# Will this change to a Trainium2 kernel pass its check?

The kernel runs 3 model parts in a row (dcn, ernie, nllbd) on the 8 cores of one Trainium2 chip. It is written with Tile and Bass and kept as a source tree under src/, which a build step joins into one file. The check builds it, runs it in the instruction-level simulator with the race detector on, and compares the outputs with a reference. The source before the change passes.

## The change

~~~diff
--- a/src/ernie/attention.py
+++ b/src/ernie/attention.py
@@ -16,17 +16,22 @@
         self.banks = scores, turned, mixed
         self.p, self.pt, self.mo = (k.new(f"{part.name}.{n}") for n in ("p", "pt", "mo"))
     def steps(self):
-        pending = None
-        for turn, s in enumerate(self.part.units):
-            now = (s, turn, self.exponents(s, turn, self.scores(s, turn)))
-            if pending:
-                self.mix(*pending)
-            pending = now
+        units = list(enumerate(self.part.units))
+        flight = []
+        for unit in units + [None, None]:
+            if unit:
+                flight.append([*unit, self.exponents(*unit, self.scores(*unit))])
+            out = self.product(*flight[-3][:2]) if len(flight) > 2 and flight[-3] else None
+            if len(flight) > 1 and flight[-2]:
+                self.flip(*flight[-2])
+            if out is not None:
+                self.keep(flight[-3][1], out)
+            if not unit:
+                flight.append(None)
             yield
-        self.mix(*pending)
         self.k.exchange.swap([(self.k[f"{self.part.name}.mp"][:], self.mo[:])])
         yield
-    def scores(self, s, turn):
+    def scores(self, turn, s):
         k, nc, tiles = self.k, self.k.nc, s // 2 + 1
         keys = k["ernie.kvall"][:, :, 0, :].rearrange("p j (t n) -> p t j n", n=c.KEYS)
         rows = k["ernie.q"][:, s].rearrange("p h n -> p (h n)")
@@ -41,24 +46,27 @@
                 nc.tensor.matmul(ps[:, n - 1], lhsT=k.ident[:], rhs=k["ernie.mask"][:, s % 2], start=False, stop=True)
             out.append(ps[:, :n].rearrange("p t j n -> p (t j n)"))
         return out
-    def exponents(self, s, turn, ps):
+    def exponents(self, turn, s, ps):
         p = self.p[:, turn % 3]
         out = [p[:, 4 * i : 4 * i + x.shape[1] // 128].rearrange("p t n -> p (t n)") for i, x in enumerate(ps)]
         softmax.exponents(self.k, ps, out, self.k["ernie.st"][:, s], self.k["ernie.tops"][:, s], c.SCALE)
         return out
-    def mix(self, s, turn, p):
-        k, nc, tiles = self.k, self.k.nc, s // 2 + 1
-        _, turned, mixed = self.banks
+    def flip(self, turn, s, p):
+        k, turned, tiles = self.k, self.banks[1], s // 2 + 1
         softmax.normalize(k, p, k["ernie.st"][:, s], k["ernie.tops"][:, s])
         pt = k.arena.bank(turned[turn % len(turned)], (128, c.KEY_TILES, 128), BF16, name="turn")
         for t in range(tiles):
-            nc.tensor.transpose(pt[:, t, :], self.p[:, turn % 3, t, :], k.ident[:])
-        flipped = self.pt[:, turn % 2, :tiles]
-        nc.scalar.copy(flipped, pt[:, :tiles])
+            k.nc.tensor.transpose(pt[:, t, :], self.p[:, turn % 3, t, :], k.ident[:])
+        k.nc.scalar.copy(self.pt[:, turn % 2, :tiles], pt[:, :tiles])
+    def product(self, turn, s):
+        k, mixed, tiles = self.k, self.banks[2], s // 2 + 1
         out = k.arena.bank(mixed[turn % len(mixed)], (128, 128), F32, name="mix")
         for t in range(tiles):
-            nc.tensor.matmul(out[:], lhsT=k["ernie.v"][:, t, :], rhs=flipped[:, t, :], start=t == 0, stop=t == tiles - 1)
+            w = self.pt[:, turn % 2, t, :]
+            k.nc.tensor.matmul(out[:], lhsT=k["ernie.v"][:, t, :], rhs=w, start=t == 0, stop=t == tiles - 1)
+        return out
+    def keep(self, s, out):
         at = s * c.ROWS - self.part.first
         mo = self.mo[:, :, at : at + c.ROWS]
-        nc.vector.tensor_copy(mo, out[:].rearrange("p (h n) -> p h n", n=c.ROWS))
+        self.k.nc.vector.tensor_copy(mo, out[:].rearrange("p (h n) -> p h n", n=c.ROWS))
 
--- a/src/nllbd/attention.py
+++ b/src/nllbd/attention.py
@@ -16,7 +16,7 @@
         if mask is not None:
             nc.tensor.matmul(s[:], lhsT=k.ident[: c.POS, : c.POS], rhs=mask, start=False, stop=True)
         softmax.exponents(k, [s[:]], [p[:, h, :n]], *_stats(k, step, h), c.SCALE)
-    fill("softmax")
+    fill(f"softmax {step}")
     for h in range(c.HEADS):
         softmax.normalize(k, [p[:, h, :n]], *_stats(k, step, h))
     mixed = k.arena.bank(banks[0], (128, c.POS), F32, name="mix")
--- a/src/nllbd/plan.py
+++ b/src/nllbd/plan.py
@@ -8,16 +8,16 @@
 OWN = ("b_q", "b_k", "b_cq", "b_ck", "b_up")
 BIAS_ROWS = ("b_v", "b_cv", "b_o", "b_co", "b_down")
 ROWS = 8 * len(NORMS) + 4 + 4
-SMALL = ("ck", "cv", "q", "k", "v", "o", "cq", "co")
-MEM, RUN = "nllbd.mem", "nllbd.run"
+SMALL = {"memory": ("ck", "cv"), "small": ("q", "k", "v", "o", "cq", "co")}
+MEM, RUN = "ernie.qkv", "nllbd.run"
 BUFFERS = [
-    ("nllbd.vec.rows", (ROWS, 128), BF16, "dcn.load", MEM),
+    ("nllbd.vec.rows", (ROWS, 128), BF16, "dcn.c1", MEM),
     ("nllbd.vec.cols", (128, ROWS), F32, "dcn.load", RUN),
     ("nllbd.rows", (1, len(BIAS_ROWS), 128), BF16, "dcn.load", RUN),
     ("nllbd.tq", (c.POS, 1), F32, "dcn.load", MEM),
     ("nllbd.tk", (c.POS, c.POS), F32, "dcn.load", MEM),
     ("nllbd.mask", (c.POS, c.POS), BF16, "dcn.load", RUN),
-    ("nllbd.mem.n", (128, c.MEM_TILES, 1024), BF16, "early.attn", MEM),
+    ("nllbd.mem.n", (128, c.MEM_TILES, 1024), BF16, "dcn.c1", MEM),
     ("nllbd.mem.t", (128, c.KT, c.MEM), BF16, MEM, MEM),
     ("nllbd.ck", (128, c.MEM), BF16, MEM, RUN),
     ("nllbd.cv", (128, c.MEM_TILES, c.OWN), BF16, MEM, RUN),
@@ -50,6 +50,8 @@
     w = lambda n: ins["nllbd_w_" + n].rearrange("(k p) n -> p k n", p=128)
     def whole(name, shape):
         return Load("nllbd." + name, shape, [(lambda t: t[:], w(name))])
-    small = [(lambda t, i=i: t[:, i], w(n)) for i, n in enumerate(SMALL)]
-    return [Load("nllbd.small", (8, 8, 128), small), whole("up", (8, c.HIDDEN)), whole("down", (32, 128))]
+    def several(load):
+        parts = [(lambda t, i=i: t[:, i], w(n)) for i, n in enumerate(SMALL[load])]
+        return Load("nllbd." + load, (len(parts), 8, 128), parts)
+    return [several("memory"), several("small"), whole("up", (8, c.HIDDEN)), whole("down", (32, 128))]
 
--- a/src/nllbd/proj.py
+++ b/src/nllbd/proj.py
@@ -6,7 +6,8 @@
 ACT = mybir.ActivationFunctionType
 ALU = mybir.AluOpType
 def small(k, name):
-    return k.stream.get("nllbd.small")[:, plan.SMALL.index(name)]
+    load = next(load for load, names in plan.SMALL.items() if name in names)
+    return k.stream.get("nllbd." + load)[:, plan.SMALL[load].index(name)]
 def heads(k, w, x, bias, out, bank):
     acc = Accumulators(k, [bank], x.shape[2], 1)
     project(k, acc, [0], [(w, 0, x, c.KT)])
--- a/src/schedule.py
+++ b/src/schedule.py
@@ -64,22 +64,21 @@
         early, late = ernie_config.EARLY, ernie_config.LATE
         qkv.own(k)
         qkv.peer(k)
+        k.nllbd_vec.turn(4)
+        nllbd_tables.mask(k)
+        steps(memory.run(k, [6, 7]))
+        k.stream.release("nllbd.memory")
         attention.values(k, 0)
-        memory.fetch(k, k.nc.sync)
-        nllbd_tables.fetch(k, k.nc.sync)
         rest = other_work(k, late)
         fill = lambda gap: steps(rest, FILL.get(gap, 0))
         front(k, early, fill)
-        k.nllbd_vec.turn(5)
-        nllbd_tables.mask(k)
-        steps(memory.run(k, [6, 7]))
         layer.run(k, [4, 5, 6, 7], fill)
         steps(rest)
-        done1 = k.done1
         store(k, 0, [(*k.done0, k.y0[:, :])], k.y0[:, :])
-        store(k, 1, [(*done1, k.y1[:, :]), (*k.done2, k.y1[:, :])], k.y1[:, :])
+        store(k, 1, [(*k.done1, k.y1[:, :]), (*k.done2, k.y1[:, :])], k.y1[:, :])
         k.exchange.finish()
-FILL = {"mo": 4, "x1": 2, "pp": 2, "over": 2, "m0": 5, "y0": 4, "norm c": 1, "m1": 4, "y1": 4, "norm m": 1, "hid": 5, "y2": 4}
+FILL = {"mo": 4, "x1": 2, "pp": 3, "over": 3}
+FILL |= {"m0": 3, "y0": 4, "norm c": 2, "softmax 1": 1, "m1": 5, "y1": 5, "norm m": 2, "hid": 6, "y2": 4}
 def steps(work, n=None):
     for _ in work if n is None else range(n):
         if n is not None:
@@ -94,7 +93,12 @@
     deep.first(k, 1, [4, 5])
     cross.layer(k, 1, [0, 1])
     k.stream.hold(k["dcn.x2o"])
-    k.stream.follow(ernie_plan.loads(k.ins, me) + nllbd_plan.loads(k.ins, me))
+    ernie, nllbd = ernie_plan.loads(k.ins, me), nllbd_plan.loads(k.ins, me)
+    k.stream.follow(ernie[:3])
+    memory.fetch(k, k.nc.sync)
+    k.stream.follow(nllbd[:1] + ernie[3:4])
+    nllbd_tables.fetch(k, k.nc.sync)
+    k.stream.follow(ernie[4:] + nllbd[1:])
     deep.second(k, 0, 2)
     cross.layer(k, 2, [0, 1])
     deep.second(k, 1, 3, lambda: norm.center(k, 6))
~~~

## Review

The change moves loads, memory projection and the ernie attention pipeline. What order do fetches, loads and layers have in src/schedule.py before the change?

~~~text
$ cat -n src/schedule.py | sed -n '1,80p'
1	from contextlib import ExitStack
2	from concourse import mybir
3	from src.common import consts, norms
4	from src.common.arena import Arena
5	from src.common.exchange import Exchange
6	from src.common.kernel import Kernel
7	from src.common.spmd import Core
8	from src.common.stream import SLOT, Stream
9	from src.dcn import config as dcn_config
10	from src.dcn import cross, deep, load, norm
11	from src.dcn import out as dcn_out
12	from src.dcn import plan as dcn_plan
13	from src.ernie import attention, mlp, oproj, qkv
14	from src.ernie import config as ernie_config
15	from src.ernie import out as ernie_out
16	from src.ernie import plan as ernie_plan
17	from src.ernie import tables as ernie_tables
18	from src.nllbd import config as nllbd_config
19	from src.nllbd import inputs, layer, memory
20	from src.nllbd import plan as nllbd_plan
21	from src.nllbd import tables as nllbd_tables
22	BF16 = mybir.dt.bfloat16
23	ET = mybir.EngineType
24	STAGES = [
25	    *("dcn.load", "dcn.c0", "dcn.d1", "dcn.c1", "dcn.d2", "dcn.d3", "ernie.qkv"),
26	    *("early.attn", "early.mlp", "nllbd.mem", "nllbd.run", "late.attn", "late.mlp"),
27	]
28	BESIDE = {
29	    "late.attn": {"early.attn", "early.mlp", "nllbd.mem", "nllbd.run"},
30	    "late.mlp": {"early.mlp", "nllbd.mem", "nllbd.run"},
31	}
32	RING = 27
33	def buffers():
34	    ring = [("ring", (128, RING * SLOT // 2), BF16, STAGES[0], STAGES[-1])]
35	    fixed = [(n, s, d, STAGES[0], STAGES[-1]) for n, s, d in consts.BUFFERS]
36	    return ring + fixed + dcn_plan.BUFFERS + ernie_plan.BUFFERS + nllbd_plan.BUFFERS
37	def shards():
38	    return dcn_config.shards() | ernie_config.shards() | nllbd_config.shards()
39	def run(tc, ins, outs):
40	    nc = tc.nc
41	    k = Kernel(tc, ins, outs)
42	    with ExitStack() as stack:
43	        k.arena = Arena(tc, STAGES, buffers(), BESIDE)
44	        k.arena.open(stack)
45	        k.y0 = nc.dram_tensor("y0_rank0", [1024, 1024], BF16)
46	        k.y1 = nc.dram_tensor("y1_rank0", [768, 1024], BF16)
47	        landing = dcn_plan.SHARED + ernie_plan.SHARED + nllbd_plan.SHARED
48	        for name in landing:
49	            k.new(name)
50	        shared = [k[n][:] for n in landing] + [k.y0[:, :], k.y1[:, :]]
51	        me = Core(nc.sync)
52	        load.vectors(k, nc.scalar)
53	        load.fetch(k, load.tiles(k), me, nc.sync)
54	        k.stream = Stream(tc, k.arena.sbuf_pool, k.arena.where["ring"], RING, nc.sync)
55	        k.stream.follow(dcn_plan.loads(ins, me))
56	        ernie_tables.fetch(k, me, nc.sync)
57	        consts.build(k)
58	        k.exchange = stack.enter_context(Exchange(tc, sems=48, shared=shared))
59	        norms.load_tables(k)
60	        stages(k, me)
61	def stages(k, me):
62	    with k.tc.manual_schedule(engines={ET.PE, ET.Activation, ET.DVE, ET.Pool, ET.SP}):
63	        first_layer(k, me)
64	        early, late = ernie_config.EARLY, ernie_config.LATE
65	        qkv.own(k)
66	        qkv.peer(k)
67	        attention.values(k, 0)
68	        memory.fetch(k, k.nc.sync)
69	        nllbd_tables.fetch(k, k.nc.sync)
70	        rest = other_work(k, late)
71	        fill = lambda gap: steps(rest, FILL.get(gap, 0))
72	        front(k, early, fill)
73	        k.nllbd_vec.turn(5)
74	        nllbd_tables.mask(k)
75	        steps(memory.run(k, [6, 7]))
76	        layer.run(k, [4, 5, 6, 7], fill)
77	        steps(rest)
78	        done1 = k.done1
79	        store(k, 0, [(*k.done0, k.y0[:, :])], k.y0[:, :])
80	        store(k, 1, [(*done1, k.y1[:, :]), (*k.done2, k.y1[:, :])], k.y1[:, :])
~~~

Lines 61 to 80 show memory.fetch and nllbd_tables.fetch after attention.values, and memory.run just before layer.run; the follow order lies beyond line 80. What do the remaining lines of src/schedule.py do with stream loads, holds and the early and late work?

~~~text
$ cat -n src/schedule.py | sed -n '80,155p'
80	        store(k, 1, [(*done1, k.y1[:, :]), (*k.done2, k.y1[:, :])], k.y1[:, :])
81	        k.exchange.finish()
82	FILL = {"mo": 4, "x1": 2, "pp": 2, "over": 2, "m0": 5, "y0": 4, "norm c": 1, "m1": 4, "y1": 4, "norm m": 1, "hid": 5, "y2": 4}
83	def steps(work, n=None):
84	    for _ in work if n is None else range(n):
85	        if n is not None:
86	            next(work, None)
87	def first_layer(k, me):
88	    load.turn(k)
89	    k.tmp = k.new("dcn.tmp")
90	    k.dcn_vec.turn(6)
91	    k.dcn_vec.add("d3", "n", dcn_config.KT)
92	    cross.layer(k, 0, [0, 1])
93	    deep.first(k, 0, [2, 3])
94	    deep.first(k, 1, [4, 5])
95	    cross.layer(k, 1, [0, 1])
96	    k.stream.hold(k["dcn.x2o"])
97	    k.stream.follow(ernie_plan.loads(k.ins, me) + nllbd_plan.loads(k.ins, me))
98	    deep.second(k, 0, 2)
99	    cross.layer(k, 2, [0, 1])
100	    deep.second(k, 1, 3, lambda: norm.center(k, 6))
101	    norm.variance(k, 7)
102	    last = deep.Third(k, [0, 1, 4, 5])
103	    last.own()
104	    ernie_tables.build(k, 6)
105	    norm.finish(k)
106	    last.peer()
107	    norm.output(k, last.acc)
108	def other_work(k, part):
109	    yield from attention.Attention(k, part, [0, 1], [2], [3]).steps()
110	    yield from oproj.run(k, part, [0, 1])
111	    norms.load_tables(k)
112	    oproj.peer(k, part, 2)
113	    yield
114	    yield from mlp.up(k, part, [(2, 3), (0, 1)])
115	    yield from mlp.down(k, part, [[0, 1, 2, 3]] * 2)
116	    ernie_out.turn(k, part, [0, 1])
117	    k.done2 = ernie_out.send(k, part)
118	    k.stream.release(*("ernie." + n for n in ("o", "gate", "up", "down")))
119	    yield
120	def store(k, i, waits, gathered):
121	    k.exchange.on_rank0(waits, [ET.SP], lambda: k.nc.sync.dma_start(out=k.outs[i][:, :], in_=gathered))
122	def front(k, part, fill):
123	    steps(attention.Attention(k, part, [4, 5], [6], [7]).steps())
124	    fill("mo")
125	    steps(oproj.run(k, part, [4]))
126	    fill("x1")
127	    oproj.peer(k, part, 5)
128	    steps(mlp.up(k, part, [(6, 7), (4, 5)]))
129	    steps(mlp.down(k, part, [[6], [7]], lambda: fill("pp")))
130	    ernie_out.turn(k, part, [4])
131	    inputs.hand_over(k, k[part.name + ".out0"])
132	    k.done1 = ernie_out.send(k, part)
133	    steps(dcn_out.send(k, [6, 7]))
~~~

The first part of src/schedule.py names Stream with RING of 27 slots on nc.sync. How do follow, get, release and hold in src/common/stream.py place loads and order their issue?

~~~text
$ cat -n src/common/stream.py | sed -n '1,80p'
1	import math
2	from concourse import mybir
3	from src.common.spmd import span
4	SLOT = 4 * 1024
5	def fetch(tc, engine, sem, moves, tiles):
6	    with tc.tile_critical(done={(sem, 16 * len(moves)): tiles}):
7	        for dst, src in moves:
8	            engine.dma_start(out=dst, in_=src).then_inc(sem, 16)
9	class Load:
10	    def __init__(self, name, shape, parts):
11	        self.name, self.shape, self.parts = name, shape, parts
12	        self.slots = -(-2 * math.prod(shape) // SLOT)
13	class Stream:
14	    def __init__(self, tc, pool, base, slots, engine):
15	        self.tc, self.pool, self.base, self.n, self.engine = tc, pool, base, slots, engine
16	        self.sems = [tc.alloc_semaphore(f"slot{i}") for i in range(slots)]
17	        self.loads, self.cursor = [], 0
18	        self.owner = [None] * slots
19	        self.tiles, self.at = {}, {}
20	    def take(self, load):
21	        at = self.cursor if self.cursor + load.slots <= self.n else 0
22	        if any(self.owner[at : at + load.slots]):
23	            return None
24	        self.owner[at : at + load.slots] = [load.name] * load.slots
25	        self.cursor = (at + load.slots) % self.n
26	        name, dtype = "w_" + load.name.replace(".", "_"), mybir.dt.bfloat16
27	        self.tiles[load.name] = self.pool.tile([128, *load.shape], dtype, name=name, offset=self.base + at * SLOT)
28	        self.at[load.name] = at
29	        return self.tiles[load.name]
30	    def issue(self, load, tile):
31	        moves = [(view(tile), src) for view, src in load.parts]
32	        fetch(self.tc, self.engine, self.sems[self.at[load.name]], moves, [tile])
33	    def follow(self, loads):
34	        self.loads += loads
35	        self.pump()
36	    def pump(self):
37	        while self.loads and (tile := self.take(self.loads[0])) is not None:
38	            self.issue(self.loads.pop(0), tile)
39	    def hold(self, tile):
40	        self.engine.keepalive_nop([self.engine.lower_ap(tile[:])])
41	    def get(self, name):
42	        assert name in self.tiles, f"{name} is not loaded: the ring is too small or out of order"
43	        return self.tiles[name]
44	    def both(self, name):
45	        return self.get(name + ".0"), self.get(name + ".1")
46	    def release(self, *names):
47	        for name in names:
48	            assert name in self.owner, name
49	            self.owner = [None if o == name else o for o in self.owner]
50	        self.pump()
51	def rows_own_first(core, w, half, cols):
52	    n = half // 128
53	    parts = []
54	    for i, start in enumerate(core.halves(half)):
55	        src = w[span(start, half), cols].rearrange("(k p) n -> p k n", p=128)
56	        parts.append((lambda t, i=i: t[:, i * n : (i + 1) * n, :], src))
57	    return parts
58	def halves(name, core, w, half, cols):
59	    for i, start in enumerate(core.halves(half)):
60	        src = w[span(start, half), cols].rearrange("(k p) n -> p k n", p=128)
61	        yield Load(f"{name}.{i}", (half // 128, cols.stop - cols.start), [(lambda t: t[:], src)])
~~~

The schedule holds dcn.x2o then follows the ernie and nllbd loads; the ring takes contiguous slots, wraps to zero when short, and pumps on release. Each load uses the semaphore of its first slot. Which stages, sizes and loads does src/nllbd/plan.py define for the moved memory tensors?

~~~text
$ cat -n src/nllbd/plan.py | sed -n '1,60p'
1	from concourse import mybir
2	from src.common.stream import Load
3	from src.nllbd import config as c
4	F32, BF16 = mybir.dt.float32, mybir.dt.bfloat16
5	ALL = (128, c.KT, c.POS)
6	WIDE = (c.POS, 1024)
7	NORMS = ("g_a", "b_a", "g_c", "b_c", "g_m", "b_m")
8	OWN = ("b_q", "b_k", "b_cq", "b_ck", "b_up")
9	BIAS_ROWS = ("b_v", "b_cv", "b_o", "b_co", "b_down")
10	ROWS = 8 * len(NORMS) + 4 + 4
11	SMALL = ("ck", "cv", "q", "k", "v", "o", "cq", "co")
12	MEM, RUN = "nllbd.mem", "nllbd.run"
13	BUFFERS = [
14	    ("nllbd.vec.rows", (ROWS, 128), BF16, "dcn.load", MEM),
15	    ("nllbd.vec.cols", (128, ROWS), F32, "dcn.load", RUN),
16	    ("nllbd.rows", (1, len(BIAS_ROWS), 128), BF16, "dcn.load", RUN),
17	    ("nllbd.tq", (c.POS, 1), F32, "dcn.load", MEM),
18	    ("nllbd.tk", (c.POS, c.POS), F32, "dcn.load", MEM),
19	    ("nllbd.mask", (c.POS, c.POS), BF16, "dcn.load", RUN),
20	    ("nllbd.mem.n", (128, c.MEM_TILES, 1024), BF16, "early.attn", MEM),
21	    ("nllbd.mem.t", (128, c.KT, c.MEM), BF16, MEM, MEM),
22	    ("nllbd.ck", (128, c.MEM), BF16, MEM, RUN),
23	    ("nllbd.cv", (128, c.MEM_TILES, c.OWN), BF16, MEM, RUN),
24	    ("nllbd.take", WIDE, BF16, "dcn.load", RUN),
25	    ("nllbd.x1", WIDE, F32, RUN, RUN),
26	    ("nllbd.x2", WIDE, F32, RUN, RUN),
27	    ("nllbd.xn", WIDE, BF16, RUN, RUN),
28	    ("nllbd.bn", (c.POS, 2, 6), F32, RUN, RUN),
29	    ("nllbd.mv", (c.POS, 4), F32, RUN, RUN),
30	    ("nllbd.h", ALL, BF16, RUN, RUN),
31	    ("nllbd.qk", (128, 2, c.POS), BF16, RUN, RUN),
32	    ("nllbd.v", (c.POS, 1, c.OWN), BF16, RUN, RUN),
33	    ("nllbd.p", (c.POS, 2, c.MEM), BF16, RUN, RUN),
34	    ("nllbd.pt", (128, 2, c.MEM_TILES, c.POS), BF16, RUN, RUN),
35	    ("nllbd.st", (c.POS, 4, 2), F32, RUN, RUN),
36	    ("nllbd.tops", (c.POS, 4, 2, 2), F32, RUN, RUN),
37	    ("nllbd.mix", (128, 2, c.POS), BF16, RUN, RUN),
38	    ("nllbd.y", (c.POS, 3, c.OWN), BF16, RUN, RUN),
39	    ("nllbd.hid", (128, 4 * c.POS), BF16, RUN, RUN),
40	    ("nllbd.out", WIDE, BF16, RUN, RUN),
41	]
42	LANDING = [
43	    *((f"nllbd.m{i}", ALL, BF16, "dcn.load", RUN) for i in range(2)),
44	    *((f"nllbd.y{i}", (c.POS, 8, c.OWN), BF16, "dcn.load", RUN) for i in range(3)),
45	    ("nllbd.hall", (128, 8, 4 * c.POS), BF16, "dcn.load", RUN),
46	]
47	BUFFERS += LANDING
48	SHARED = ["nllbd.take", *(name for name, *_ in LANDING)]
49	def loads(ins, core):
50	    w = lambda n: ins["nllbd_w_" + n].rearrange("(k p) n -> p k n", p=128)
51	    def whole(name, shape):
52	        return Load("nllbd." + name, shape, [(lambda t: t[:], w(name))])
53	    small = [(lambda t, i=i: t[:, i], w(n)) for i, n in enumerate(SMALL)]
54	    return [Load("nllbd.small", (8, 8, 128), small), whole("up", (8, c.HIDDEN)), whole("down", (32, 128))]
~~~

The ring rules and the hold are known from src/common/stream.py. Which ernie buffers live in which stages, and what are the indices of the ernie loads that the change splits at 3 and 4?

~~~text
$ cat -n src/ernie/plan.py | sed -n '1,80p'
1	from concourse import mybir
2	from src.common.stream import Load, rows_own_first
3	from src.common.spmd import span
4	from src.ernie import config as c
5	F32, BF16 = mybir.dt.float32, mybir.dt.bfloat16
6	BOTH = (128, 2 * c.KT, c.TOK)
7	QKV, ATTN = "ernie.qkv", "late.attn"
8	BUFFERS = [
9	    ("ernie.vec.rows", (16, 128), BF16, "dcn.load", "dcn.d3"),
10	    ("ernie.vec.cols", (128, 16), F32, "dcn.load", "late.mlp"),
11	    ("ernie.tab.n", (c.TILE, 4, c.DIM // 2), BF16, "dcn.load", "dcn.d3"),
12	    ("ernie.tab.d", (c.TILE, 4, c.DIM), BF16, "dcn.load", "dcn.d3"),
13	    ("ernie.tab", (128, 2, c.TOK), BF16, "dcn.load", QKV),
14	    ("ernie.tabr", (128, 2, c.TOK), F32, QKV, QKV),
15	    ("ernie.turn", (128, 128), BF16, "dcn.load", QKV),
16	    ("ernie.tq", (128, 2), F32, "dcn.load", "dcn.d3"),
17	    ("ernie.tk", (128, 4, c.KEYS), F32, "dcn.load", "dcn.d3"),
18	    ("ernie.mask", (128, 2, 4, c.KEYS), BF16, "dcn.load", ATTN),
19	    ("ernie.sq", BOTH, BF16, QKV, QKV),
20	    ("ernie.r", (128, c.TOK), F32, QKV, QKV),
21	    ("ernie.gx", BOTH, BF16, QKV, QKV),
22	    ("ernie.kv", (128, 2, c.TOK), BF16, QKV, "early.attn"),
23	    ("ernie.qs", (128, 2, 2, c.TOK), BF16, QKV, QKV),
24	    ("ernie.rope", (128, 2, 2, 2, c.TOK), BF16, QKV, QKV),
25	    ("ernie.kvall", (128, 4, 2, c.TOK), BF16, "dcn.load", ATTN),
26	    ("ernie.vt", (128, c.KEY_TILES, 4, c.KEYS), BF16, QKV, QKV),
27	    ("ernie.v", (128, c.KEY_TILES, c.DIM), BF16, QKV, ATTN),
28	    ("ernie.q", (128, c.UNITS, c.HEADS, c.ROWS), BF16, QKV, ATTN),
29	    ("ernie.st", (128, c.UNITS, 2), F32, QKV, ATTN),
30	    ("ernie.tops", (128, c.UNITS, 2, 2), F32, QKV, ATTN),
31	]
32	SHARED = ["ernie.kvall"]
33	def part_buffers(part):
34	    n, tiles, name = part.n, part.units[0] // 2 + 1, part.name
35	    block = (128, c.KT, n)
36	    attn, rest = name + ".attn", name + ".mlp"
37	    own = [
38	        ("p", (128, 3, tiles, 128), BF16, attn, attn),
39	        ("pt", (128, 2, tiles, 128), BF16, attn, attn),
40	        ("mo", (128, c.HEADS, n), BF16, attn, rest),
41	        ("x1", block, F32, rest, rest),
42	        ("x1o", block, BF16, rest, rest),
43	        ("gx", (128, 2 * c.KT, 2, n), BF16, rest, rest),
44	        ("sq", (128, 2 * c.KT, 2, n), BF16, rest, rest),
45	        ("r", (128, 2 * n), F32, rest, rest),
46	        ("act", (128, 2, 3, part.group, 2 * n), BF16, rest, rest),
47	        ("hid", (128, c.MT, 2 * n), BF16, rest, rest),
48	        ("part", (128, 3, c.KT, n), BF16, rest, rest),
49	        ("yo", block, BF16, rest, rest),
50	        *((f"out{i}", (rows, c.HALF), BF16, rest, rest) for i, rows in enumerate(part.tiles)),
51	    ]
52	    three = (128, 3, c.KT, n)
53	    landing = [("mp", (128, c.HEADS, n), BF16), ("x1p", three, BF16), ("pp", three, BF16)]
54	    own += [(s, shape, d, "dcn.load", rest) for s, shape, d in landing]
55	    return [(f"{name}.{s}", *spec) for s, *spec in own]
56	BUFFERS += part_buffers(c.EARLY) + part_buffers(c.LATE)
57	SHARED += [f"{p.name}.{s}" for p in (c.EARLY, c.LATE) for s in ("mp", "x1p", "pp")]
58	def loads(ins, core):
59	    w = {n: ins[f"ernie_w_{n}"] for n in ("q", "k", "v", "o", "gate", "up", "down")}
60	    cut = c.HALF
61	    def cols(n, i, width=cut):
62	        return rows_own_first(core, w[n], c.HALF, slice(i * width, (i + 1) * width))
63	    both = [
64	        (lambda t, view=view, i=i: view(t[:, :, i * c.DIM : (i + 1) * c.DIM]), src)
65	        for i, n in enumerate(("k", "v"))
66	        for view, src in cols(n, 0, c.DIM)
67	    ]
68	    out = [Load("ernie.kv", (8, 2 * c.DIM), both)]
69	    out += [Load(f"ernie.q.{i}", (8, cut), cols("q", i)) for i in range(2)]
70	    out += [Load("ernie.o", (16, cut), rows_own_first(core, w["o"], 1024, slice(0, cut)))]
71	    out += [Load(f"ernie.{n}", (8, c.HIDDEN), cols(n, 0, c.HIDDEN)) for n in ("gate", "up")]
72	    parts = [
73	        (lambda t, h=h: t[:, :, h * cut : (h + 1) * cut], w["down"][:, span(at, cut)].rearrange("(k p) n -> p k n", p=128))
74	        for h, at in enumerate(core.halves(c.HALF))
75	    ]
76	    return out + [Load("ernie.down", (c.MT, 2 * cut), parts)]
~~~

The stage list in src/schedule.py starts with dcn.load and dcn.c0. Which dcn buffers live until dcn.c1 or later, and what ring loads stand before the ernie loads?

~~~text
$ cat -n src/dcn/plan.py | sed -n '1,80p'
1	from concourse import mybir
2	from src.common.stream import halves
3	from src.dcn import config as c
4	F32, BF16 = mybir.dt.float32, mybir.dt.bfloat16
5	BLOCK = (128, c.KT, c.ROWS)
6	BUFFERS = [
7	    ("dcn.n0", (c.LEAD, 2, c.HALF), BF16, "dcn.load", "dcn.load"),
8	    ("dcn.n1", (c.NEXT, 2, c.HALF), BF16, "dcn.load", "dcn.load"),
9	    ("dcn.n2", (c.NEXT, 2, c.HALF), BF16, "dcn.load", "dcn.load"),
10	    ("dcn.vec.rows", (36, 128), BF16, "dcn.load", "dcn.load"),
11	    ("dcn.vec.cols", (128, 36), F32, "dcn.load", "dcn.d3"),
12	    ("dcn.x0o", BLOCK, BF16, "dcn.load", "dcn.d2"),
13	    ("dcn.x0p", BLOCK, BF16, "dcn.load", "dcn.d2"),
14	    ("dcn.x1o", BLOCK, BF16, "dcn.c0", "dcn.d2"),
15	    ("dcn.x1p", BLOCK, BF16, "dcn.load", "dcn.c1"),
16	    ("dcn.x2o", BLOCK, BF16, "dcn.c1", "dcn.d2"),
17	    ("dcn.x2p", BLOCK, BF16, "dcn.load", "dcn.d2"),
18	    ("dcn.x3o", BLOCK, BF16, "dcn.d2", "dcn.d2"),
19	    ("dcn.h1o", (128, 2 * c.KT, c.ROWS), BF16, "dcn.d1", "dcn.d3"),
20	    ("dcn.h1p", (128, 2 * c.KT, c.ROWS), BF16, "dcn.load", "dcn.d2"),
21	    ("dcn.h2o", BLOCK, BF16, "dcn.d2", "ernie.qkv"),
22	    ("dcn.h2p", BLOCK, BF16, "dcn.load", "dcn.d3"),
23	    ("dcn.tmp", (128, 2, c.ROWS), BF16, "dcn.load", "dcn.d2"),
24	    ("dcn.cen", BLOCK, BF16, "dcn.d2", "dcn.d3"),
25	    ("dcn.sq", BLOCK, BF16, "dcn.d2", "dcn.d2"),
26	    ("dcn.stat.o", (128, 2, c.ROWS), F32, "dcn.d2", "ernie.qkv"),
27	    ("dcn.stat.p", (128, 2, c.ROWS), F32, "dcn.load", "dcn.d3"),
28	    ("dcn.work", BLOCK, F32, "dcn.d3", "dcn.d3"),
29	    ("dcn.t", BLOCK, BF16, "dcn.d3", "dcn.d3"),
30	    ("dcn.ab", (128, 2, c.ROWS), BF16, "dcn.d3", "dcn.d3"),
31	    ("dcn.small", (128, 3, c.ROWS), F32, "dcn.d3", "dcn.d3"),
32	    ("dcn.yo", BLOCK, BF16, "dcn.d3", "late.mlp"),
33	    ("dcn.yp", (128, c.KT, 2 * c.NEXT), BF16, "dcn.load", "ernie.qkv"),
34	    ("dcn.out0", (c.LEAD, c.HALF), BF16, "late.attn", "late.attn"),
35	    ("dcn.out1", (c.NEXT, c.HALF), BF16, "late.attn", "late.attn"),
36	    ("dcn.out2", (c.NEXT, c.HALF), BF16, "late.attn", "late.attn"),
37	]
38	SHARED = ["dcn.x1p", "dcn.x2p", "dcn.h1p", "dcn.h2p", "dcn.stat.p", "dcn.yp"]
39	def loads(ins, core):
40	    out = []
41	    for name in ("c0", "d1.0", "d1.1", "c1", "d2", "c2", "d3"):
42	        key, _, part = name.partition(".")
43	        cols = slice(int(part or 0) * c.HALF, (int(part or 0) + 1) * c.HALF)
44	        out += halves("dcn." + name, core, ins["dcn_w_" + key], c.HALF * (2 if key == "d2" else 1), cols)
45	    return out
~~~

Stages govern lifetimes, but the way addresses are assigned is not yet shown. How does src/common/arena.py pick offsets, run out of space and hand out banks?

~~~text
$ cat -n src/common/arena.py | sed -n '1,80p'
1	from concourse import bass, mybir
2	LIMIT = 207 * 1024
3	BANKS = 8
4	BANK_BYTES = 2048
5	def _size(shape, dtype):
6	    n = mybir.dt.size(dtype)
7	    for d in shape[1:]:
8	        n *= d
9	    return -(-n // 64) * 64
10	class Arena:
11	    def __init__(self, tc, stages, buffers, beside):
12	        self.tc, self.where, self.specs, self.when = tc, {}, {}, {}
13	        place = {name: i for i, name in enumerate(stages)}
14	        for name, shape, dtype, first, last in buffers:
15	            assert name not in self.specs, name
16	            self.specs[name] = (shape, dtype)
17	            used = set(stages[place[first] : place[last] + 1])
18	            self.when[name] = used, used.union(*(beside.get(s, ()) for s in used))
19	        self._place()
20	    def _meet(self, a, b):
21	        (a, near_a), (b, near_b) = self.when[a], self.when[b]
22	        return bool(a & near_b or b & near_a)
23	    def _place(self):
24	        size = {n: _size(*spec) for n, spec in self.specs.items()}
25	        for name in sorted(size, key=lambda n: (-size[n], n)):
26	            at = 0
27	            for lo, hi in sorted((self.where[o], self.where[o] + size[o]) for o in self.where if self._meet(o, name)):
28	                if at + size[name] <= lo:
29	                    break
30	                at = max(at, hi)
31	            self.where[name] = at
32	        self.top = max(self.where[n] + size[n] for n in size)
33	        assert self.top <= LIMIT, f"SBUF plan needs {self.top} bytes per partition: {sorted((-s, n) for n, s in size.items())[:50]}"
34	    def open(self, stack):
35	        self.sbuf_pool = stack.enter_context(self.tc.tile_pool(name="arena", bufs=1))
36	        self.psum_pool = stack.enter_context(self.tc.tile_pool(name="banks", bufs=1, space=bass.MemoryType.PSUM))
37	    def sb(self, name):
38	        shape, dtype = self.specs[name]
39	        return self.sbuf_pool.tile(list(shape), dtype, name=name.replace(".", "_"), offset=self.where[name])
40	    def bank(self, index, shape, dtype=mybir.dt.float32, name="acc"):
41	        assert _size(shape, dtype) <= BANK_BYTES and index < BANKS, (index, shape)
42	        return self.psum_pool.tile(list(shape), dtype, name=name, offset=index * BANK_BYTES)
~~~

The arena places buffers by stage overlap. In the changed steps, None is appended only after the drain turn has worked, so the second last unit is flipped twice and the last is never kept in mo. Other hazards are bank 4, the SP order and the moved lives of the nllbd memory buffers (nllbd.mem.n now spans dcn.c1 to ernie.qkv). Does lib/concourse detect a read of unwritten SBUF?

~~~text
$ grep -rnE '[Uu]ninit|[Uu]nwritten|never written|not written|before (it is |being )?written|released tile|stale' lib/concourse
(library or docs, not printed)
~~~

Which lines of src hold the units of the EARLY and LATE parts, mo and the normalize function?

~~~text
$ grep -rnE 'EARLY|LATE|units|\.mo\b|def normalize|nllbd_vec|memory\.(fetch|run)|nllbd\.small|mem\.n"' src
src/ernie/config.py:29:    def units(self):
src/ernie/config.py:31:EARLY = Part("early", 0, 48, 3, (48,))
src/ernie/config.py:32:LATE = Part("late", 48, 144, 1, (72, 72))
src/ernie/plan.py:34:    n, tiles, name = part.n, part.units[0] // 2 + 1, part.name
src/ernie/plan.py:56:BUFFERS += part_buffers(c.EARLY) + part_buffers(c.LATE)
src/ernie/plan.py:57:SHARED += [f"{p.name}.{s}" for p in (c.EARLY, c.LATE) for s in ("mp", "x1p", "pp")]
src/ernie/attention.py:17:        self.p, self.pt, self.mo = (k.new(f"{part.name}.{n}") for n in ("p", "pt", "mo"))
src/ernie/attention.py:20:        for turn, s in enumerate(self.part.units):
src/ernie/attention.py:27:        self.k.exchange.swap([(self.k[f"{self.part.name}.mp"][:], self.mo[:])])
src/ernie/attention.py:62:        mo = self.mo[:, :, at : at + c.ROWS]
src/ernie/oproj.py:10:    for half, mixed in enumerate((k[name + ".mo"], k[name + ".mp"])):
src/nllbd/proj.py:9:    return k.stream.get("nllbd.small")[:, plan.SMALL.index(name)]
src/nllbd/proj.py:13:    k.nc.scalar.activation(out, acc(0), ACT.Identity, bias=k.nllbd_vec.col(bias))
src/nllbd/layer.py:15:    k.stream.release("nllbd.small")
src/nllbd/inputs.py:17:    nc, v = k.nc, k.nllbd_vec
src/nllbd/tables.py:10:    k.nllbd_vec = Vectors(k, "nllbd.vec", items, engine)
src/nllbd/mlp.py:10:        k.nc.scalar.activation(hid[:, m * c.POS : (m + 1) * c.POS], acc(m), ACT.Relu, bias=k.nllbd_vec.col("b_up", m))
src/nllbd/plan.py:20:    ("nllbd.mem.n", (128, c.MEM_TILES, 1024), BF16, "early.attn", MEM),
src/nllbd/plan.py:54:    return [Load("nllbd.small", (8, 8, 128), small), whole("up", (8, c.HIDDEN)), whole("down", (32, 128))]
src/nllbd/memory.py:7:    n = k.new("nllbd.mem.n")
src/nllbd/memory.py:11:    nc, n, t = k.nc, k["nllbd.mem.n"], k.new("nllbd.mem.t")
src/schedule.py:64:        early, late = ernie_config.EARLY, ernie_config.LATE
src/schedule.py:68:        memory.fetch(k, k.nc.sync)
src/schedule.py:73:        k.nllbd_vec.turn(5)
src/schedule.py:75:        steps(memory.run(k, [6, 7]))
src/common/softmax.py:14:def normalize(k, out, cols, parts):
~~~

How a check of reads would follow the written bytes is not shown yet. Config line 29 defines units. Which lib lines track initialised bytes?

~~~text
$ grep -rnE 'uninitialized|nan_fill|poison' lib/concourse
(library or docs, not printed)
~~~

The search in src placed units in src/ernie/config.py lines 29 to 32, with EARLY at 0 for 48 and LATE at 48 for 144 rows. Which unit numbers, in which order, does each part hold?

~~~text
$ cat -n src/ernie/config.py | sed -n '1,40p'
1	from dataclasses import dataclass
2	STRIDE = 4
3	TOK = 192
4	TILE = 96
5	HALF = 512
6	KT = HALF // 128
7	HEADS = 8
8	DIM = 128
9	ROWS = 16
10	UNITS = TOK // ROWS
11	KEYS = 32
12	KEY_TILES = TOK // KEYS
13	HIDDEN = 768
14	MT = HIDDEN // 128
15	SCALE = 0.088388348
16	EPS = 1e-6
17	NEG = -(2.0**30)
18	@dataclass(frozen=True)
19	class Part:
20	    name: str
21	    first: int
22	    n: int
23	    group: int
24	    tiles: tuple
25	    @property
26	    def span(self):
27	        return slice(self.first, self.first + self.n)
28	    @property
29	    def units(self):
30	        return list(reversed(range(self.first // ROWS, (self.first + self.n) // ROWS)))
31	EARLY = Part("early", 0, 48, 3, (48,))
32	LATE = Part("late", 48, 144, 1, (72, 72))
33	def shards():
34	    die = ("core_b", "hbm")
35	    out = {f"ernie_w_{n}": (None, "hbm") for n in ("q", "k", "v", "o")}
36	    out |= {f"ernie_w_{n}": (None, die) for n in ("gate", "up")}
37	    return out | {"ernie_w_down": (die, None)}
38	def rows_of(view, first, n, at):
39	    return view.rearrange("(n s) f -> n s f", s=STRIDE)[first : first + n, at, :].rearrange("n o f -> n (o f)")
~~~

The src search placed normalize in src/common/softmax.py line 14, which the changed steps would run twice on the second last unit. What does normalize write, and would a second pass over the same p and st change its values?

~~~text
$ cat -n src/common/softmax.py | sed -n '1,40p'
1	from concourse import mybir
2	ALU = mybir.AluOpType
3	ACT = mybir.ActivationFunctionType
4	AX = mybir.AxisListType
5	def exponents(k, scores, out, cols, parts, scale):
6	    nc, n = k.nc, len(scores)
7	    for i, s in enumerate(scores):
8	        nc.vector.tensor_reduce(parts[:, 0, i : i + 1], s, axis=AX.XY if len(s.shape) > 2 else AX.X, op=ALU.max)
9	    if n > 1:
10	        nc.vector.tensor_tensor(parts[:, 0, 0:1], parts[:, 0, 0:1], parts[:, 0, 1:2], op=ALU.max)
11	    nc.vector.tensor_scalar(cols[:, 0:1], parts[:, 0, 0:1], -scale, None, op0=ALU.mult)
12	    for i, s in enumerate(scores):
13	        nc.scalar.activation(out[i], s, ACT.Exp, bias=cols[:, 0:1], scale=scale, accum_out=parts[:, 1, i : i + 1])
14	def normalize(k, out, cols, parts):
15	    nc = k.nc
16	    if len(out) > 1:
17	        nc.vector.tensor_tensor(parts[:, 1, 0:1], parts[:, 1, 0:1], parts[:, 1, 1:2], op=ALU.add)
18	    nc.vector.reciprocal(cols[:, 1:2], parts[:, 1, 0:1])
19	    for o in out:
20	        nc.vector.tensor_scalar(o, o, cols[:, 1:2], None, op0=ALU.mult)
~~~

softmax.py lines 14 to 20 show that normalize scales p in place and, for two score blocks, adds the partial sum again, so a repeat alters values. config.py line 30 gives EARLY the units 2, 1, 0 and LATE 11 down to 3. The library search did not show how tiles reusing written bytes are checked. Does the run report an unwritten part of mo?

## Verdict

1. The change moves nllbd.memory loading and projection forward, splits nllbd.small, and delays product and keep by one unit in ernie attention.
2. Before, steps mixed each pending unit and mixed the last one after the loop, so mo was complete before exchange.swap (src/ernie/attention.py line 27).
3. Now None is appended after the drain turn's work. EARLY has units 2, 1, 0 (config.py lines 30 and 31). Turn index 3 still sees unit 0 as flight[-1], so it repeats product and keep of unit 2 and flip of unit 1. Turn index 4 sees None, unit 0, unit 1: it keeps unit 1 and flips unit 0. Then the loop ends; unit 0 gets no product or keep.
4. keep is the writer of mo, at s * 16 - first. Columns 0 to 15 of early.mo stay unwritten, yet swap reads self.mo[:] and oproj.py line 10 takes mo. LATE misses unit 3 likewise. This weighs most: a read of unwritten SBUF, or bytes of an older tensor.
5. The repeated flip also scales p again (softmax.py lines 18 to 20), giving wrong values.
6. Open, since memory.py, tables.py, qkv.py and dcn sizes were not read: bank 4 and banks 6 and 7 against live accumulators, SP order of the earlier fetches, arena top with nllbd.mem.n from dcn.c1, and ring fit with one and three slots. Each is likely harmless.

Forecast: bad read.

## The check

~~~text
tile_stack_dcn_ernie_nllbd.py: 37 modules, 1401 lines
E   concourse.bass_interp.WorkerFailure: Worker process crashed during simulation: 1 (exit code 1), 4 (exit code 1), 5 (exit code 1), 6 (exit code 1)
E   Worker 1 raised RuntimeError: Attempt to read data for sbuf tensor early_mo_2193 (id: 109) accessed memory that's potentially conflicting with
E     - dcn_x2p_101 (debug: Some(OpDebugInfo(OpDebugInfoData { op_name: None, tensorizer_id: None, filename: Some("tile_stack_dcn_ernie_nllbd.py"), lineno: Some(42), bass_funcname: Some("common_arena__Arena.sb"), kernel_name: Some("test_tile_stack_dcn_ernie_nllbd:timed_kernel"), 
E     - dcn_x3o_1246 (debug: Some(OpDebugInfo(OpDebugInfoData { op_name: None, tensorizer_id: None, filename: Some("tile_stack_dcn_ernie_nllbd.py"), lineno: Some(42), bass_funcname: Some("common_arena__Arena.sb"), kernel_name: Some("test_tile_stack_dcn_ernie_nllbd:timed_kernel"), 
E    [len(self.mem_ids) = 160]
E   caused by RuntimeError: in instruction I-2249: OpDebugInfo(OpDebugInfoData { op_name: None, tensorizer_id: None, filename: Some("tile_stack_dcn_ernie_nllbd.py"), lineno: Some(96), bass_funcname: Some("common_exchange__Exchange._send"), kernel_name: Some("test_tile_stack_dcn_ernie_nllbd:timed_kernel"), 
E   (The other workers' errors are in this exception's `raised`, and on stderr.)
1 failed
~~~

## Finding the cause

The verdict of a bad read held: the run names early_mo, read in Exchange._send, over bytes of dcn_x2p and dcn_x3o. Which exact lines does the changed steps loop now have in src/ernie/attention.py, and where does it append None?

~~~text
$ cat -n src/ernie/attention.py | sed -n '1,72p'
1	from concourse import mybir
2	from src.common import softmax
3	from src.ernie import config as c
4	F32, BF16 = mybir.dt.float32, mybir.dt.bfloat16
5	def values(k, bank):
6	    pt = k.arena.bank(bank, (128, c.KEY_TILES, c.DIM), BF16, name="turn")
7	    vt = k.new("ernie.vt")
8	    k.nc.scalar.copy(vt[:], k["ernie.kvall"][:, :, 1, :].rearrange("p j (t n) -> p t j n", n=c.KEYS))
9	    for t in range(c.KEY_TILES):
10	        k.nc.tensor.transpose(pt[:, t, :], vt[:, t].rearrange("p j n -> p (j n)"), k.ident[:])
11	    k.nc.vector.tensor_copy(k.new("ernie.v")[:], pt[:])
12	    k.new("ernie.st"), k.new("ernie.tops")
13	class Attention:
14	    def __init__(self, k, part, scores, turned, mixed):
15	        self.k, self.part = k, part
16	        self.banks = scores, turned, mixed
17	        self.p, self.pt, self.mo = (k.new(f"{part.name}.{n}") for n in ("p", "pt", "mo"))
18	    def steps(self):
19	        units = list(enumerate(self.part.units))
20	        flight = []
21	        for unit in units + [None, None]:
22	            if unit:
23	                flight.append([*unit, self.exponents(*unit, self.scores(*unit))])
24	            out = self.product(*flight[-3][:2]) if len(flight) > 2 and flight[-3] else None
25	            if len(flight) > 1 and flight[-2]:
26	                self.flip(*flight[-2])
27	            if out is not None:
28	                self.keep(flight[-3][1], out)
29	            if not unit:
30	                flight.append(None)
31	            yield
32	        self.k.exchange.swap([(self.k[f"{self.part.name}.mp"][:], self.mo[:])])
33	        yield
34	    def scores(self, turn, s):
35	        k, nc, tiles = self.k, self.k.nc, s // 2 + 1
36	        keys = k["ernie.kvall"][:, :, 0, :].rearrange("p j (t n) -> p t j n", n=c.KEYS)
37	        rows = k["ernie.q"][:, s].rearrange("p h n -> p (h n)")
38	        banks, out = self.banks[0], []
39	        for first in range(0, tiles, 4):
40	            n = min(4, tiles - first)
41	            at = banks[(first // 4 if tiles > 4 else turn) % len(banks)]
42	            ps = k.arena.bank(at, (128, 4, 4, c.KEYS), F32, name="score")
43	            last = first + n == tiles
44	            nc.tensor.matmul(ps[:, :n], lhsT=rows, rhs=keys[:, first : first + n], start=True, stop=not last)
45	            if last:
46	                nc.tensor.matmul(ps[:, n - 1], lhsT=k.ident[:], rhs=k["ernie.mask"][:, s % 2], start=False, stop=True)
47	            out.append(ps[:, :n].rearrange("p t j n -> p (t j n)"))
48	        return out
49	    def exponents(self, turn, s, ps):
50	        p = self.p[:, turn % 3]
51	        out = [p[:, 4 * i : 4 * i + x.shape[1] // 128].rearrange("p t n -> p (t n)") for i, x in enumerate(ps)]
52	        softmax.exponents(self.k, ps, out, self.k["ernie.st"][:, s], self.k["ernie.tops"][:, s], c.SCALE)
53	        return out
54	    def flip(self, turn, s, p):
55	        k, turned, tiles = self.k, self.banks[1], s // 2 + 1
56	        softmax.normalize(k, p, k["ernie.st"][:, s], k["ernie.tops"][:, s])
57	        pt = k.arena.bank(turned[turn % len(turned)], (128, c.KEY_TILES, 128), BF16, name="turn")
58	        for t in range(tiles):
59	            k.nc.tensor.transpose(pt[:, t, :], self.p[:, turn % 3, t, :], k.ident[:])
60	        k.nc.scalar.copy(self.pt[:, turn % 2, :tiles], pt[:, :tiles])
61	    def product(self, turn, s):
62	        k, mixed, tiles = self.k, self.banks[2], s // 2 + 1
63	        out = k.arena.bank(mixed[turn % len(mixed)], (128, 128), F32, name="mix")
64	        for t in range(tiles):
65	            w = self.pt[:, turn % 2, t, :]
66	            k.nc.tensor.matmul(out[:], lhsT=k["ernie.v"][:, t, :], rhs=w, start=t == 0, stop=t == tiles - 1)
67	        return out
68	    def keep(self, s, out):
69	        at = s * c.ROWS - self.part.first
70	        mo = self.mo[:, :, at : at + c.ROWS]
71	        self.k.nc.vector.tensor_copy(mo, out[:].rearrange("p (h n) -> p h n", n=c.ROWS))
~~~

The append of None stands at lines 29 and 30, after product, flip and keep have taken their entries at lines 24 to 28. Moving it ahead of line 24 makes the two drain turns process the next units. Does the kernel pass once each unit is flipped and kept once?

The message names early_mo, read by Exchange._send over bytes that dcn_x2p and dcn_x3o last wrote. In src/ernie/attention.py line 30 appends None only after lines 24 to 28 have used flight. For EARLY, the units are 2, 1, 0. In the first drain turn flight[-3] and flight[-2] are still units 2 and 1, so keep of unit 2 and flip of unit 1 repeat. In the second, flight[-3] is unit 1 and flight[-2] is unit 0; then the loop ends. Unit 0 is never passed to product and keep, so mo columns 0 to 15 are unwritten when line 32 swaps self.mo[:]. The change's late append of None set it off. The repeated flip also normalizes p twice.

~~~diff
--- a/src/ernie/attention.py
+++ b/src/ernie/attention.py
@@ -21,13 +21,13 @@
         for unit in units + [None, None]:
             if unit:
                 flight.append([*unit, self.exponents(*unit, self.scores(*unit))])
+            else:
+                flight.append(None)
             out = self.product(*flight[-3][:2]) if len(flight) > 2 and flight[-3] else None
             if len(flight) > 1 and flight[-2]:
                 self.flip(*flight[-2])
             if out is not None:
                 self.keep(flight[-3][1], out)
-            if not unit:
-                flight.append(None)
             yield
         self.k.exchange.swap([(self.k[f"{self.part.name}.mp"][:], self.mo[:])])
         yield
~~~

The read of early_mo should find all 48 columns written, and late_mo all 144, so the bad read should disappear. Each unit is normalized once. The check likely passes, unless one of the parts of the change that were not read holds a second fault.

~~~text
tile_stack_dcn_ernie_nllbd.py: 37 modules, 1401 lines
Relative error of output 0 in the simulator: 4.282e-03
Relative error of output 1 in the simulator: 5.258e-03
Relative error of output 2 in the simulator: 6.212e-03
1 passed
~~~

The fix was run again with one part left out at a time (lines of the changed kernel):
- src/ernie/attention.py:24: needed; without it: E   concourse.bass_interp.WorkerFailure: Worker process crashed during simulation: 2 (exit code 1), 3 (exit code 1), 4 (exit code 1), 6 (exit code 1), 8 (exit code 1)
- src/ernie/attention.py:29: needed; without it: E   concourse.bass_interp.WorkerFailure: Worker process crashed during simulation: 1 (exit code 1)

## Why

In src/ernie/attention.py the changed loop appended None to flight only after product, flip and keep had taken their entries. The first drain turn therefore repeated product, flip and keep of the turn before, and the second ended one unit short. For EARLY, with units 2, 1, 0, unit 0 never reached keep, so columns 0 to 15 of early.mo stayed unwritten when exchange.swap took self.mo[:]. The run stopped in Exchange._send on a read of early_mo. With None appended before product, the check passed. The repeated flip also normalized unit 1 twice; the runs do not isolate its effect on values.

In the source before the change and in the version that passed, each unit's columns of mo were written before the swap read mo; in the failing version the last unit's were not.

Read before the verdict: src/schedule.py:1-80, src/schedule.py:80-155, src/common/stream.py:1-80, src/nllbd/plan.py:1-60, src/ernie/plan.py:1-80, src/dcn/plan.py:1-80, src/common/arena.py:1-80, src/ernie/config.py:1-40, src/common/softmax.py:1-40.
